# Will this change to a Trainium2 kernel pass its check?

The kernel runs 3 model parts in a row (glmedge, zamba, falcon3) on the 8 cores of one Trainium2 chip. It is written with Tile and Bass and kept as a source tree under src/, which a build step joins into one file. The check builds it, runs it in the instruction-level simulator with the race detector on, and compares the outputs with a reference. The source before the change passes.

## The change

~~~diff
--- a/src/common/residual.py
+++ b/src/common/residual.py
@@ -9,13 +9,15 @@
 def partial_sums(k):
     k.partials += 1
     return k.arena.tile(PARTIAL, [P, CORES, OWN + 2], BF16, "partial", k.partials)
-def add_parts(k, parts):
-    add, count = k.nc.vector.tensor_tensor, CORES
-    while count > 2:
-        count //= 2
-        add(parts[:, :count, :OWN], parts[:, :count, :OWN], parts[:, count : 2 * count, :OWN], ALU.add)
+def add_parts(k, parts, on_pe=True):
+    if on_pe:
+        bank = k.arena.single("parts")
+        for r in range(CORES):
+            k.nc.tensor.matmul(bank[:, :OWN], k.consts.ident[:], parts[:, r, :OWN], start=r == 0, stop=r == CORES - 1)
+        return bank[:, :OWN]
     total = k.arena.tile(TOTAL, [P, OWN], F32, "total")
-    add(total[:], parts[:, 0, :OWN], parts[:, 1, :OWN], ALU.add)
+    for r in range(1, CORES):
+        k.nc.gpsimd.tensor_tensor(total[:], total[:] if r > 1 else parts[:, 0, :OWN], parts[:, r, :OWN], ALU.add)
     return total[:]
 def send_turned(k, i, x, gain):
     nc = k.nc
--- a/src/falcon3/chain.py
+++ b/src/falcon3/chain.py
@@ -5,7 +5,7 @@
 from src.falcon3.qkv import operand, project
 from src.falcon3.rope import rotate, to_dimensions
 from src.falcon3.scores import attend
-def decode(k, f, x3, after):
+def decode(k, f, x3):
     rows, squares = pick_rows(k, f, x3)
     yield 1500
     send_rows(k, f, rows, squares)
@@ -27,8 +27,6 @@
     mixed = mix(k, f, probs_t, p_new, v_new)
     yield 1000
     k.stream.need("falcon3 out")
-    while not after():
-        yield 200
     project_out(k, f, mixed)
     yield k.exchange.left("falcon3") + 2500
     finish(k, f, x3)
--- a/src/falcon3/plan.py
+++ b/src/falcon3/plan.py
@@ -12,7 +12,7 @@
 Q_T, K_NEW, DIAGONAL, P_NEW, MIX_T, FACTOR, STATS, SQUARES, PROBS_T = (
     Place("temp_a", at) for at in (7168, 7296, 7360, 7424, 7488, 7616, 7680, 7712, 5696)
 )
-ROWS_T, SENT = Place("temp_a", 7840), Place("temp_a", 3072)
+ROWS_T, SENT = Place("temp_a", 7840), Place("temp_a", 8192)
 class Falcon3:
     def __init__(self, k):
         self.k, self.w, self.keys = k, k.of(NAME), {}
--- a/src/glmedge/finish.py
+++ b/src/glmedge/finish.py
@@ -1,13 +1,14 @@
 from src.common.residual import X2, add_parts, send_turned
 from src.common.types import ALU, BF16, OWN, P, TILES
 def finish(k, g, i):
-    yield k.exchange.left(("a", i)) + (1000, 1000, 3000)[i]
-    total = add_parts(k, k.exchange.a[i][:])
+    yield k.exchange.left(("a", i)) + (2000, 1000, 8000)[i]
+    total = add_parts(k, k.exchange.a[i][:], on_pe=i != 1)
+    yield 4500 if i == 1 else 0
     if i == 0:
         g.all_x2 = k.arena.tile(X2, [P, TILES, OWN], BF16, "x2")
     x2 = g.x2[i] = g.all_x2[:, i, :]
     k.nc.vector.tensor_tensor(x2, total, g.x1[i][:], ALU.add)
-    yield 4000
+    yield (1500, 5500, 2500)[i]
     send_turned(k, i, x2, k.vectors.own("g_a_zamba"))
     if i == TILES - 1:
         yield k.exchange.left(("b", i)) + 3000
--- a/src/schedule.py
+++ b/src/schedule.py
@@ -50,7 +50,6 @@
     loom.weave(mlp.gate_up(k, g, 0, (0, 1)), second)
     z.load_weights()
     loom.until(lambda: last.done and second.done, second, last)
-    z.load_states()
     z.make_constants()
     f.make_constants()
     sides, keys_0 = [], Side(keys.turn_keys(k, f, 0), 8000)
@@ -76,13 +75,15 @@
             sides.append(factor)
         if i < 2:
             loom.weave(mlp.gate_up(k, g, i + 1, (1,)), keys_0, *sides)
+        if i == 0:
+            z.load_states()
     return sides
 def finished(k, g, z, i):
     end = glmedge_finish.finish(k, g, i)
     while i not in g.x2:
         yield next(end)
     after = next(end, 0)
-    yield k.exchange.left(("b", i)) + (1000, 4000, 4000)[i]
+    yield k.exchange.left(("b", i)) + (1000, 2500, 5000)[i]
     yield from inproj.factors(k, z, i)
     if after:
         yield 1000
@@ -96,10 +97,11 @@
         while 0 not in z.x3:
             yield next(end)
         ends.append(Side(end, 8000))
+        yield 1000
         while not turned.done:
             yield 500
         falcon3_rope.spread_zero(k, f)
-        yield from falcon3_chain.decode(k, f, z.x3[0], lambda: z.sent == 3)
+        yield from falcon3_chain.decode(k, f, z.x3[0])
     for i in range(3):
         rest = sides + ends
         if i:
--- a/src/zamba/finish.py
+++ b/src/zamba/finish.py
@@ -8,6 +8,7 @@
     yield k.exchange.left(("a", i)) + (0, 2000, 500)[i]
     factor = z.end_factor(i)
     rstd_of_parts(k, factor[:], sums(k.exchange.a[i][:]), ALL_CHANNELS, EPS)
+    yield 1500
     total = add_parts(k, k.exchange.a[i][:])
     if i == 0:
         z.all_x3 = k.arena.tile(X3, [P, TILES, OWN], BF16, "x3")
~~~

## Review

The change moves the eight-part sum from the vector engine to the tensor engine (for glmedge tile 1 to gpsimd), moves SENT, drops a wait for z.sent and moves load_states. What does src/common/residual.py hold around add_parts, and which arena names does it use for the sum?

~~~text
$ cat -n src/common/residual.py | sed -n '1,70p'
1	from src.common.arena import Place
2	from src.common.exchange import sums
3	from src.common.norms import sum_squares
4	from src.common.transposes import turn
5	from src.common.types import ALU, BF16, CORES, F32, OWN, P, TILES
6	X1, ROUNDED, X2, X3 = Place("resid", 0, 1024, TILES), Place("resid", 3072, 512, TILES), Place("resid", 3072), Place("resid", 0)
7	SENT, JUNK = Place("resid", 4608, 544, TILES), Place("resid", 6240)
8	PARTIAL, TOTAL = Place("partial", 0, 4128, 2), Place("temp_a", 8192)
9	def partial_sums(k):
10	    k.partials += 1
11	    return k.arena.tile(PARTIAL, [P, CORES, OWN + 2], BF16, "partial", k.partials)
12	def add_parts(k, parts):
13	    add, count = k.nc.vector.tensor_tensor, CORES
14	    while count > 2:
15	        count //= 2
16	        add(parts[:, :count, :OWN], parts[:, :count, :OWN], parts[:, count : 2 * count, :OWN], ALU.add)
17	    total = k.arena.tile(TOTAL, [P, OWN], F32, "total")
18	    add(total[:], parts[:, 0, :OWN], parts[:, 1, :OWN], ALU.add)
19	    return total[:]
20	def send_turned(k, i, x, gain):
21	    nc = k.nc
22	    sent = k.arena.tile(SENT, [P, OWN + 2], BF16, "sent", i)
23	    junk = k.arena.tile(JUNK, [P, OWN], BF16, "junk")
24	    sum_squares(nc, sums(sent[:]), x, junk[:])
25	    bank = k.arena.single("turned", BF16)[:].rearrange("p (n f) -> p n f", n=8)
26	    turn(nc, k.consts, bank, [x[:, j::2] for j in range(2)])
27	    out = sent[:, :OWN].rearrange("p (n f) -> p n f", n=2)
28	    nc.vector.tensor_tensor(out, bank[:, :2, :], gain.unsqueeze(2).to_broadcast([P, 2, P]), ALU.mult)
29	    k.exchange.gather(("b", i), k.exchange.b[i][:], sent[:])
~~~

add_parts places its total at temp_a 8192; the diff now puts falcon3's SENT at the same temp_a 8192. How does the arena place tiles and banks?

~~~text
$ cat -n src/common/arena.py | sed -n '1,60p'
1	from typing import NamedTuple
2	from src.common.types import F32, P
3	REGIONS = {
4	    "gate_up": 49152,
5	    "down": 24576,
6	    "qkv": 16384,
7	    "wo": 8192,
8	    "zin": 37120,
9	    "ring_a": 3 * 4128,
10	    "ring_b": 3 * 4128,
11	    "small_x": 1024,
12	    "const": 4288,
13	    "resid": 6784,
14	    "partial": 2 * 4128,
15	    "temp_a": 9216,
16	    "temp_b": 23072,
17	}
18	BANK = 2048
19	class Place(NamedTuple):
20	    region: str
21	    offset: int
22	    size: int = 0
23	    copies: int = 1
24	    def at(self, i):
25	        return START[self.region] + self.offset + (i % self.copies) * self.size
26	def starts():
27	    at, out = 0, {}
28	    for name, size in REGIONS.items():
29	        assert size % 32 == 0, name
30	        out[name] = at
31	        at += size
32	    return out
33	START = starts()
34	class Arena:
35	    MAIN, SIDE, SINGLE = (0, 2), (4,), (6, 7)
36	    def __init__(self, tc, stack):
37	        self.sbuf = stack.enter_context(tc.sbuf_pool(name="arena", bufs=1))
38	        self.psum = stack.enter_context(tc.psum_pool(name="banks", bufs=1))
39	        self.turn = {self.MAIN: 0, self.SIDE: 0, self.SINGLE: 0}
40	    def tile(self, place, shape, dtype, name, i=0):
41	        width = 4 if dtype == F32 else 2
42	        for n in shape[1:]:
43	            width *= n
44	        end = place.offset + (place.size * place.copies if place.size else width)
45	        assert end <= REGIONS[place.region] and (not place.size or width <= place.size), (name, end, width)
46	        return self.sbuf.tile(list(shape), dtype, name=f"{name}_{i}", offset=place.at(i))
47	    def _banks(self, name, slots, size, dtype):
48	        self.turn[slots] += 1
49	        at = slots[(self.turn[slots] - 1) % len(slots)] * BANK
50	        return self.psum.tile([P, size // (4 if dtype == F32 else 2)], dtype, name=name, offset=at)
51	    def pair(self, name):
52	        self.turn[self.MAIN] += 1
53	        at = self.MAIN[(self.turn[self.MAIN] - 1) % len(self.MAIN)]
54	        return [self.psum.tile([P, 512], F32, name=f"{name}_{n}", offset=(at + n) * BANK) for n in range(2)]
55	    def main(self, n, name):
56	        return self.psum.tile([P, 512], F32, name=name, offset=n * BANK)
57	    def wide(self, name):
58	        return self._banks(name, self.SIDE, 2 * BANK, F32)
59	    def single(self, name, dtype=F32):
60	        return self._banks(name, self.SINGLE, BANK, dtype)
~~~

The arena gives plain offsets; an end bound is asserted, and singles alternate between banks 6 and 7 on a turn counter. In what order does src/schedule.py weave load_states and the finishes?

~~~text
$ cat -n src/schedule.py | sed -n '1,80p'
1	from concourse import mybir
2	from src.common.weave import Side, drain
3	from src.falcon3 import chain as falcon3_chain, keys, rope as falcon3_rope
4	from src.falcon3.plan import Falcon3
5	from src.glmedge import attention, finish as glmedge_finish, mlp, prologue, qkv, wo
6	from src.glmedge.plan import Glmedge
7	from src.zamba import chain, finish as zamba_finish, inproj, out
8	from src.zamba.plan import Zamba
9	ENGINES = {getattr(mybir.EngineType, name) for name in ("PE", "Activation", "DVE", "Pool", "SP")}
10	def loads(k, g, z, f):
11	    g.load_first()
12	    g.load_rest()
13	    for layer in (g, z, f):
14	        layer.load_vectors()
15	def attention_part(k, g):
16	    loom, due = k.loom, k.exchange.due
17	    loom.weave(prologue.first_norm(k, g, 0))
18	    attend = []
19	    for i in range(3):
20	        norm = Side(prologue.first_norm(k, g, i + 1) if i < 2 else iter(()))
21	        loom.weave(qkv.project(k, g, i), norm, *attend)
22	        drain(norm)
23	        if i == 0:
24	            g.load_own()
25	            k.vectors.load()
26	        attend.append(Side(attention.attend(k, g, i)))
27	    loom.until(lambda: attend[1].done, *attend[:2])
28	    loom.reach(due["a", 0])
29	    k.vectors.turn()
30	    k.stream.release(4)
31	    loom.weave(wo.attention_out(k, g, 0))
32	    norm = Side(wo.second_norm(k, g, 0))
33	    loom.until(lambda: norm.done, norm, attend[2])
34	    k.stream.release(4)
35	    loom.reach(due["a", 1], attend[2])
36	    loom.weave(wo.attention_out(k, g, 1), attend[2])
37	    norm = Side(wo.second_norm(k, g, 1))
38	    loom.until(lambda: norm.done and attend[2].done, norm, attend[2])
39	    def last_tile():
40	        yield from wo.attention_out(k, g, 2, side=True)
41	        yield from wo.second_norm(k, g, 2)
42	    return Side(last_tile())
43	def mlp_part(k, g, z, f, last):
44	    loom = k.loom
45	    first, second = Side(mlp.factor(k, g, 0)), Side(mlp.factor(k, g, 1))
46	    loom.until(lambda: first.done, first)
47	    k.stream.need("gate and up")
48	    k.stream.release(4)
49	    loom.stream.wait = 0
50	    loom.weave(mlp.gate_up(k, g, 0, (0, 1)), second)
51	    z.load_weights()
52	    loom.until(lambda: last.done and second.done, second, last)
53	    z.load_states()
54	    z.make_constants()
55	    f.make_constants()
56	    sides, keys_0 = [], Side(keys.turn_keys(k, f, 0), 8000)
57	    for i in range(3):
58	        turned = Side(mlp.turn_hidden(k, g, i), 3000)
59	        if i < 2:
60	            loom.until(lambda: i + 1 in g.factor_m, *sides)
61	            loom.weave(mlp.gate_up(k, g, i + 1, (0,)), turned, keys_0, *sides)
62	        else:
63	            drain(keys_0)
64	            z.start()
65	            loom.until(lambda: 0 in z.row, *sides)
66	            k.stream.need("values")
67	            loom.weave(inproj.project_steps_and_states(k, z, 0), turned, *sides)
68	            loom.weave(inproj.project_values(k, z, 0, (0, 1)), turned, *sides)
69	        loom.until(lambda: turned.done, turned, *sides)
70	        k.stream.need("down")
71	        k.stream.rate = 190.0
72	        loom.weave(mlp.down(k, g, i), keys_0, *sides)
73	        sides.append(Side(finished(k, g, z, i)))
74	        if i == 0:
75	            factor = Side(mlp.factor(k, g, 2))
76	            sides.append(factor)
77	        if i < 2:
78	            loom.weave(mlp.gate_up(k, g, i + 1, (1,)), keys_0, *sides)
79	    return sides
80	def finished(k, g, z, i):
~~~

What does the rest of src/schedule.py show of the order of x3 and decode?

~~~text
$ cat -n src/schedule.py | sed -n '80,136p'
80	def finished(k, g, z, i):
81	    end = glmedge_finish.finish(k, g, i)
82	    while i not in g.x2:
83	        yield next(end)
84	    after = next(end, 0)
85	    yield k.exchange.left(("b", i)) + (1000, 4000, 4000)[i]
86	    yield from inproj.factors(k, z, i)
87	    if after:
88	        yield 1000
89	        yield from end
90	def zamba_part(k, g, z, f, sides):
91	    loom = k.loom
92	    turned = Side(keys.turn_keys(k, f, 1))
93	    ends, before = [turned], None
94	    def first_output():
95	        end = zamba_finish.finish(k, z, 0, g.x2[0])
96	        while 0 not in z.x3:
97	            yield next(end)
98	        ends.append(Side(end, 8000))
99	        while not turned.done:
100	            yield 500
101	        falcon3_rope.spread_zero(k, f)
102	        yield from falcon3_chain.decode(k, f, z.x3[0], lambda: z.sent == 3)
103	    for i in range(3):
104	        rest = sides + ends
105	        if i:
106	            loom.until(lambda: i in z.row, *rest)
107	            loom.weave(inproj.project_steps_and_states(k, z, i), before, *rest)
108	        first = Side(chain.decays_and_links(k, z, i))
109	        if i:
110	            loom.weave(inproj.project_values(k, z, i, (0, 1)), before, first, *rest)
111	            loom.until(lambda: before.done, before, first, *rest)
112	            k.stream.need("out")
113	            loom.weave(out.project_out(k, z, i - 1), first, *rest)
114	            if i == 2:
115	                k.root.store()
116	            ends.append(Side(first_output() if i == 1 else zamba_finish.finish(k, z, i - 1, g.x2[i - 1])))
117	            rest = sides + ends
118	        loom.weave(inproj.project_values(k, z, i, (2, 3)), first, *rest)
119	        before = Side(chain.values_and_mix(k, z, i))
120	        k.stream.need("gate")
121	        loom.weave(inproj.project_gate(k, z, i), first, before, *rest)
122	        loom.until(lambda: first.done, first, before, *rest)
123	    loom.until(lambda: before.done, before, *ends)
124	    loom.weave(out.project_out(k, z, 2), *ends)
125	    k.root.store()
126	    ends.append(Side(zamba_finish.finish(k, z, 2, g.x2[2])))
127	    loom.until(lambda: all(side.done for side in sides + ends), *sides, *ends)
128	def run(k):
129	    g, z, f = Glmedge(k), Zamba(k), Falcon3(k)
130	    with k.tc.manual_schedule(engines=ENGINES):
131	        loads(k, g, z, f)
132	        sides = mlp_part(k, g, z, f, attention_part(k, g))
133	        f.load_weights()
134	        k.stream.rate = 240.0
135	        zamba_part(k, g, z, f, sides)
136	        k.exchange.close()
~~~

SENT moves to the total's address; load_states now follows down(0) and gate_up(1); decode runs as a side without the z.sent wait. Where does src/falcon3/chain.py call project_out, and what came before it?

~~~text
$ cat -n src/falcon3/chain.py | sed -n '1,36p'
1	from src.falcon3.finish import finish, store
2	from src.falcon3.handover import pick_rows, send_rows
3	from src.falcon3.mix import mix, spread_new, turn_probs
4	from src.falcon3.out import project_out
5	from src.falcon3.qkv import operand, project
6	from src.falcon3.rope import rotate, to_dimensions
7	from src.falcon3.scores import attend
8	def decode(k, f, x3, after):
9	    rows, squares = pick_rows(k, f, x3)
10	    yield 1500
11	    send_rows(k, f, rows, squares)
12	    yield k.exchange.left("rows")
13	    operand(k, f)
14	    yield 2000
15	    k.stream.need("falcon3 qkv")
16	    turned, v_new = rotate(k, f, project(k, f))
17	    yield 2500
18	    q_t, k_new = to_dimensions(k, f, turned)
19	    yield 1500
20	    probs = attend(k, f, q_t, k_new)
21	    yield 3500
22	    probs_t, diagonal = turn_probs(k, f, probs)
23	    yield 1200
24	    p_new = spread_new(k, f, diagonal)
25	    yield 700
26	    k.stream.need("falcon3 values")
27	    mixed = mix(k, f, probs_t, p_new, v_new)
28	    yield 1000
29	    k.stream.need("falcon3 out")
30	    while not after():
31	        yield 200
32	    project_out(k, f, mixed)
33	    yield k.exchange.left("falcon3") + 2500
34	    finish(k, f, x3)
35	    yield 9000
36	    store(k)
~~~

Which tiles and which send does src/falcon3/out.py use?

~~~text
$ cat -n src/falcon3/out.py | sed -n '1,20p'
1	from src.common.types import BF16, CORES, OWN
2	from src.falcon3.config import BATCH, HEADS
3	from src.falcon3.plan import PART
4	GROUP, BLOCK = 32, 512
5	def project_out(k, f, mix_t):
6	    nc = k.nc
7	    bank = k.arena.single("fwo")
8	    for n in range(2 * HEADS):
9	        head, half = n // 2, n % 2
10	        for group in range(4):
11	            x = mix_t[:, half, head * BATCH : head * BATCH + BATCH]
12	            w = f.wo[n, group * BLOCK : group * BLOCK + BLOCK]
13	            out = bank[GROUP * group : GROUP * group + BATCH, :]
14	            nc.tensor.matmul(out, x, w, start=n == 0, stop=n == 2 * HEADS - 1, tile_position=(0, GROUP * group))
15	    part = f.tile(PART, [BATCH, CORES, OWN], BF16, "fpart")
16	    for group in range(4):
17	        copy = nc.vector.tensor_copy if group % 2 else nc.scalar.copy
18	        rows = bank[GROUP * group : GROUP * group + BATCH, :].rearrange("p (s c) -> p s c", s=2)
19	        copy(part[:, 2 * group : 2 * group + 2, :], rows)
20	    k.exchange.scatter("falcon3", k.exchange.a[0][:BATCH, :, :OWN], part[:])
~~~

What does src/zamba/out.py use for partials, and where does it raise z.sent?

~~~text
$ cat -n src/zamba/out.py | sed -n '1,26p'
1	from src.common.exchange import sums
2	from src.common.norms import sum_squares
3	from src.common.residual import partial_sums
4	from src.common.transposes import turn
5	from src.common.types import ALU, BF16, CORES, OWN, P
6	from src.zamba.plan import MIX_T
7	def turn_gated(k, z, i):
8	    nc = k.nc
9	    gated, square = z.gated[i], z.stat(3)
10	    bank = k.arena.single("mix_t", BF16)[:].rearrange("p (n f) -> p n f", n=8)
11	    turn(nc, k.consts, bank, [gated[:, m * P : m * P + P] for m in range(4)])
12	    mix_t = z.mix_t[i] = k.arena.tile(MIX_T, [P, 4, P], BF16, "mix_t", i)
13	    nc.vector.tensor_tensor(mix_t[:], bank[:, :4, :], k.vectors["g_o"].unsqueeze(2).to_broadcast([P, 4, P]), ALU.mult)
14	    partial = z.partial = partial_sums(k)
15	    sum_squares(nc, square[:], gated[:].rearrange("p (s c) -> p s c", s=2), partial[:, :2, :OWN])
16	    nc.vector.tensor_copy(sums(partial[:]), square[:].unsqueeze(1).to_broadcast([P, CORES, 1]))
17	def project_out(k, z, i):
18	    pipe, partial, mix_t = k.pipe, z.partial, z.mix_t[i]
19	    for c in range(4):
20	        bank, out = k.arena.main(2 + c % 2, "zout"), partial[:, 2 * c : 2 * c + 2, :OWN]
21	        products = [(bank[:], mix_t[:, m, :], z.wo[m, slice(512 * c, 512 * c + 512)], m == 0, m == 3) for m in range(4)]
22	        evacuate = lambda: pipe.copy_out(c % 2, out, bank[:].rearrange("p (s c) -> p s c", s=2), [bank, partial])
23	        pipe.piece(products, [mix_t, *z.wo.tiles], evacuate)
24	        yield 512 * 4
25	    k.exchange.scatter(("a", i), k.exchange.a[i][:], partial[:])
26	    z.sent = i + 1
~~~

The falcon3 scatter writes exchange.a[0] of the peers, and z.sent is raised after each zamba scatter. What does src/zamba/plan.py load in load_states, and where do the states lie?

~~~text
$ cat -n src/zamba/plan.py | sed -n '1,80p'
1	from concourse import bass
2	from src.common.arena import Place
3	from src.common.stream import Weight
4	from src.common.types import ALU, BF16, F32, KT, P, TILES, TOKENS, WIDTH
5	from src.zamba.config import ALL_CHANNELS, CHANNELS, GROUPS, HEADS, NAME, STATE, TAPS
6	WZ, WVAL, WBC, WDT, WO = Place("zin", 0), Place("zin", 16384), Place("zin", 32768), Place("zin", 36864), Place("qkv", 0)
7	SKIP, FACTORS = Place("const", 3936), Place("const", 4064, 32, TILES)
8	U, INTER, TAPS_D, SKIP_D = (Place("temp_b", at) for at in (0, 3872, 14592, 19712))
9	VAL_T, GATED = Place("temp_b", 4896), Place("temp_b", 4896)
10	PUT, GET = Place("temp_b", 5920, 256, TILES), Place("temp_b", 6688)
11	VAL_DT, MIX_T, DECAYED = Place("temp_b", 6944), Place("temp_b", 6944), Place("temp_b", 7968, 1024, 2)
12	STEPS, FADE, CROSS = Place("temp_b", 10016), Place("temp_b", 10016), Place("temp_b", 12064)
13	FACTOR_ROW, DIAGONAL, DECAYS = Place("temp_b", 12832, 512, 2), Place("temp_b", 13856), Place("temp_b", 14368)
14	SILU_Z, SMALL, STATS = Place("temp_b", 20736, 1024, 2), Place("temp_b", 22784, 32, 5), Place("temp_b", 14464, 32, 4)
15	TILES_U = CHANNELS // P + 1
16	class Zamba:
17	    def __init__(self, k):
18	        self.k, self.w = k, k.of(NAME)
19	        self.factor, self.row, self.u_bank, self.steps, self.silu_z = ({} for _ in range(5))
20	        self.x, self.e, self.dt, self.log, self.fade, self.decays = ({} for _ in range(6))
21	        self.put, self.get, self.cross, self.val_t, self.decayed, self.gated, self.mix_t, self.x3 = ({} for _ in range(8))
22	        self.sent = 0
23	    def small(self, n, name, dtype=F32):
24	        return self.k.arena.tile(SMALL, [P, HEADS], dtype, name, n)
25	    def stat(self, n):
26	        return self.k.arena.tile(STATS, [P, 1], F32, "zstat", n)
27	    def end_factor(self, i):
28	        return self.k.arena.tile(FACTORS, [P, 1], F32, "end_factor", i)
29	    def parts(self, rank):
30	        group = rank // 2 * STATE
31	        starts = (rank * CHANNELS, ALL_CHANNELS + group, ALL_CHANNELS + GROUPS * STATE + group)
32	        return [bass.ds(start, width) for start, width in zip(starts, (CHANNELS, STATE, STATE))]
33	    def load_vectors(self):
34	        w, v = self.w, self.k.vectors
35	        v.pair("g_a_zamba", w["g_a"])
36	        v.column("g_o", w["g_o"].rearrange("(n c) -> n c", c=P))
37	        def rows(view):
38	            values, put, get = (w["taps"][:, columns] for columns in self.parts(self.k.early_rank))
39	            for m in range(TILES_U - 1):
40	                yield view[TAPS * m : TAPS * m + TAPS, :], values[:, m * P : m * P + P]
41	            yield view[TAPS * m + TAPS :, :STATE], put
42	            yield view[TAPS * m + TAPS :, STATE:], get
43	        v.columns("taps", TAPS * TILES_U, rows)
44	        for name in ("dt_bias", "a_log", "skip"):
45	            v.spread(name, w[name][:])
46	    def make_constants(self):
47	        k, nc, v = self.k, self.k.nc, self.k.vectors
48	        self.bias, self.rate = v.on_all("dt_bias"), v.on_all("a_log")
49	        k.tables.exp(self.rate, self.rate)
50	        nc.vector.tensor_scalar_mul(self.rate, self.rate, -1.0)
51	        skip = k.arena.tile(SKIP, [P, CHANNELS // P], F32, "skip")
52	        for half in range(2):
53	            rows = slice(half * STATE, half * STATE + STATE)
54	            nc.vector.tensor_copy(skip[rows, :], v.on_all("skip")[rows, half::2])
55	        self.skip_d = self._diagonals(SKIP_D, skip[:], "skip_d")
56	        self.taps_d = self._diagonals(TAPS_D, v["taps"], "taps_d")
57	    def start(self):
58	        self.u = self.k.arena.tile(U, [P, TILES_U, TAPS - 1 + TOKENS], BF16, "u")
59	        self.k.nc.vector.memset(self.u[:, :, : TAPS - 1], 0.0)
60	    def _diagonals(self, place, columns, name):
61	        n = columns.shape[1]
62	        out = self.k.arena.tile(place, [P, n, P], BF16, name)
63	        ident = self.k.consts.ident[:].unsqueeze(1).to_broadcast([P, n, P])
64	        self.k.nc.gpsimd.tensor_tensor(out[:], ident, columns.unsqueeze(2).to_broadcast([P, n, P]), ALU.mult)
65	        return out
66	    def load_states(self):
67	        w, gpsimd = self.w, self.k.nc.gpsimd
68	        self.wdt = self.k.arena.tile(WDT, [P, KT, HEADS], BF16, "wdt")
69	        self.wbc = self.k.arena.tile(WBC, [P, KT, 2 * STATE], BF16, "wbc")
70	        rows, tiles = "(r p j) c -> p r j c", "p (r j) c -> p r j c"
71	        _, put, get = (w["w_u"][:, columns] for columns in self.parts(self.k.early_rank))
72	        with self.k.nc.allow_non_contiguous_dma(reason="few columns"):
73	            gpsimd.dma_start(self.wdt[:].rearrange(tiles, j=2), w["w_dt"].rearrange(rows, p=P, j=2))
74	            for source, at in ((put, slice(0, STATE)), (get, slice(STATE, 2 * STATE))):
75	                for j in range(2):
76	                    gpsimd.dma_start(self.wbc[:, :, at].rearrange(tiles, j=2)[:, :, j], source.rearrange(rows, p=P, j=2)[:, :, j])
77	    def load_weights(self):
78	        k, w, add = self.k, self.w, self.k.stream.add
79	        self.wz, self.wval = (Weight(k, at, name, WIDTH, CHANNELS, 2, "pair") for at, name in ((WZ, "wz"), (WVAL, "wval")))
80	        values = w["w_u"][:, self.parts(k.rank)[0]]
~~~

Which part, copy and send use SENT in src/falcon3/handover.py?

~~~text
$ cat -n src/falcon3/handover.py | sed -n '1,27p'
1	from src.common.transposes import turn
2	from src.common.types import ALU, BF16, CORES, F32, P
3	from src.falcon3.config import BATCH, FIRST, STEP
4	from src.falcon3.plan import ROWS_T, SENT, SQUARES
5	ROWS = 2 * BATCH
6	def pick_rows(k, f, x3):
7	    nc = k.nc
8	    bank = k.arena.single("rows_t", BF16)[:].rearrange("p (n f) -> p n f", n=8)
9	    turn(nc, k.consts, bank, [x3[:, j::2] for j in range(2)])
10	    picked = bank[:, :2, FIRST : FIRST + STEP * ROWS : STEP]
11	    rows, squares = f.tile(ROWS_T, [P, 2, ROWS], BF16, "rows_t_sb"), f.tile(SQUARES, [P, 2, ROWS], BF16, "fsquares")
12	    nc.vector.tensor_copy(rows[:], picked)
13	    nc.vector.tensor_tensor(squares[:], rows[:], rows[:], ALU.mult)
14	    return rows, squares
15	def send_rows(k, f, rows, squares):
16	    nc = k.nc
17	    total = k.arena.single("fsums")
18	    for n in range(2):
19	        nc.tensor.matmul(total[:, :ROWS], k.consts.ones[:], squares[:, n, :], start=n == 0, stop=n == 1)
20	    sent = f.tile(SENT, [P, CORES, 64], BF16, "fsent")
21	    gain = k.vectors.own("g_a_falcon").unsqueeze(1).unsqueeze(3).to_broadcast([P, 4, 2, BATCH])
22	    for half in range(2):
23	        mine = rows[:, :, half * BATCH : half * BATCH + BATCH].unsqueeze(1).to_broadcast([P, 4, 2, BATCH])
24	        nc.vector.tensor_tensor(sent[:, half::2, :ROWS].rearrange("p s (n b) -> p s n b", n=2), mine, gain, ALU.mult)
25	        sums = total[:, half * BATCH : half * BATCH + BATCH].unsqueeze(1).to_broadcast([P, 4, BATCH])
26	        nc.vector.tensor_copy(sent[:, half::2, ROWS:].bitcast(F32), sums)
27	    k.exchange.scatter("rows", k.exchange.small[:], sent[:])
~~~

What does src/zamba/finish.py do after add_parts, and who reads its total?

~~~text
$ cat -n src/zamba/finish.py | sed -n '1,23p'
1	from src.common.exchange import sums
2	from src.common.norms import rstd_of_parts
3	from src.common.residual import X3, add_parts
4	from src.common.types import ALU, BF16, OWN, P, TILES
5	from src.zamba.config import ALL_CHANNELS, EPS
6	def finish(k, z, i, x2):
7	    nc = k.nc
8	    yield k.exchange.left(("a", i)) + (0, 2000, 500)[i]
9	    factor = z.end_factor(i)
10	    rstd_of_parts(k, factor[:], sums(k.exchange.a[i][:]), ALL_CHANNELS, EPS)
11	    total = add_parts(k, k.exchange.a[i][:])
12	    if i == 0:
13	        z.all_x3 = k.arena.tile(X3, [P, TILES, OWN], BF16, "x3")
14	    x3 = z.x3[i] = z.all_x3[:, i, :]
15	    nc.vector.scalar_tensor_tensor(x3, total, factor[:], x2, ALU.mult, ALU.add)
16	    if i < TILES - 1:
17	        yield 1
18	        k.root.collect(1, range(i, i + 1), z.all_x3[:, i : i + 1])
19	    else:
20	        arrived = k.exchange.b[i]
21	        k.root.send(arrived[:], lambda r: arrived[:, r, :OWN], x3)
22	        yield 6000
23	        k.root.store((k.root.rows(1, i), arrived[:, :, :OWN]))
~~~

Each core's a[0] sum feeds x3[0] and its rows. Open hazard: parts now takes a bank of the shared turn. What does a yield of 0 in src/common/weave.py let other sides do?

~~~text
$ cat -n src/common/weave.py | sed -n '1,33p'
1	COLUMNS_PER_NS = 1.5
2	class Side:
3	    def __init__(self, steps, wait=0):
4	        self.steps, self.wait, self.done = steps, wait, False
5	    def pass_time(self, ns):
6	        self.wait -= ns
7	        while not self.done and self.wait <= 0:
8	            wait = next(self.steps, None)
9	            self.done, self.wait = wait is None, wait or 0
10	    def drain(self):
11	        for _ in self.steps:
12	            pass
13	        self.done = True
14	def drain(*sides):
15	    for side in sides:
16	        side.drain()
17	class Loom:
18	    def __init__(self):
19	        self.clock, self.stream = 0, None
20	    def _pass_time(self, ns, sides):
21	        self.clock += ns
22	        for side in sides:
23	            side.pass_time(ns)
24	    def weave(self, main, *sides):
25	        for columns in main:
26	            ns = columns / COLUMNS_PER_NS
27	            self._pass_time(ns, sides)
28	            self.stream.pass_time(ns)
29	    def until(self, ready, *sides):
30	        while not ready():
31	            self._pass_time(250, sides)
32	    def reach(self, time, *sides):
33	        self.until(lambda: self.clock >= time, *sides)
~~~

Side.pass_time continues at once on a yield of 0, so parts and x2 stay together for i 0 and 2. Does inproj.factors use wdt or wbc, which load_states now makes later, and is factor_row held over a yield?

~~~text
$ cat -n src/zamba/inproj.py | sed -n '1,62p'
1	from src.common.exchange import sums
2	from src.common.norms import rstd_of_parts
3	from src.common.tables import SILU
4	from src.common.types import ACT, ALU, BF16, F32, KT, P, WIDTH
5	from src.zamba.config import CHANNELS, EPS, HEADS, TAPS
6	from src.zamba.plan import DIAGONAL, FACTOR_ROW, SILU_Z, TILES_U
7	EACH = 4
8	def factors(k, z, i):
9	    nc = k.nc
10	    factor = z.factor[i] = z.stat(i)
11	    rstd_of_parts(k, factor[:], sums(k.exchange.b[i][:]), WIDTH, EPS)
12	    yield 2500
13	    diagonal = k.arena.tile(DIAGONAL, [P, 2, P], BF16, "diagonal", i)
14	    nc.vector.tensor_scalar_mul(diagonal[:, 0, :], k.consts.ident[:], factor[:])
15	    nc.vector.scalar_tensor_tensor(diagonal[:, 1, :], k.consts.ident[:], factor[:], diagonal[:, 0, :], ALU.mult, ALU.subtract)
16	    yield 1500
17	    bank = k.arena.single("factor_row")
18	    for part in range(2):
19	        nc.tensor.matmul(bank[:, :P], k.consts.ones[:], diagonal[:, part, :], start=part == 0, stop=part == 1)
20	    z.row[i] = k.arena.tile(FACTOR_ROW, [P, P], F32, "factor_row", i)
21	    nc.scalar.copy(z.row[i][:], bank[:, :P])
22	def to_tokens(k, z, i, row, tiles):
23	    count = tiles.stop - tiles.start
24	    raw = z.u_bank[i][tiles.start // (TILES_U - 1)][:, : count * P].rearrange("p (m f) -> p m f", m=count)
25	    out = z.u[:, tiles, TAPS - 1 + i * P : TAPS - 1 + i * P + P]
26	    k.nc.vector.tensor_tensor(out, raw, row[:].unsqueeze(1).to_broadcast([P, count, P]), ALU.mult)
27	def project_steps_and_states(k, z, i):
28	    nc = k.nc
29	    z.u_bank[i] = [k.arena.main(n, f"u{n}") for n in range(2)]
30	    bank = z.u_bank[i][1]
31	    z.steps[i] = bank[:, P : P + HEADS]
32	    for n in range(KT):
33	        k.stream.mark = nc.tensor.matmul(z.steps[i], k.exchange.operand(i, n), z.wdt[:, n, :], start=n == 0, stop=n == KT - 1).ins.name
34	        yield 50
35	    for n in range(KT):
36	        k.stream.mark = nc.tensor.matmul(bank[:, :P], z.wbc[:, n, :], k.exchange.operand(i, n), start=n == 0, stop=n == KT - 1).ins.name
37	        yield P
38	    to_tokens(k, z, i, z.row[i], slice(TILES_U - 1, TILES_U))
39	def project_values(k, z, i, tiles):
40	    bank = z.u_bank[i][0]
41	    for m in tiles:
42	        for n in range(KT):
43	            w = z.wval[n, m * P : m * P + P]
44	            to = bank[:, m * P : m * P + P]
45	            k.stream.mark = k.nc.tensor.matmul(to, w, k.exchange.operand(i, n), start=n == 0, stop=n == KT - 1).ins.name
46	            yield P
47	    if m == TILES_U - 2:
48	        to_tokens(k, z, i, z.row[i], slice(0, TILES_U - 1))
49	def project_gate(k, z, i):
50	    bank, factor, pipe = k.arena.main(2, "z"), z.factor[i], k.pipe
51	    silu_z = k.arena.tile(SILU_Z, [P, CHANNELS], BF16, "silu_z", i)
52	    def evacuate():
53	        pipe.act(lambda: k.nc.scalar.activation(silu_z[:], bank[:, :CHANNELS], ACT.Silu, scale=factor[:]))
54	        return {(pipe.by_act, 1): [silu_z, bank, factor]}
55	    for first in range(0, KT, EACH):
56	        products = [(bank[:, :CHANNELS], k.exchange.operand(i, n), z.wz[n], n == 0, n == KT - 1) for n in range(first, first + EACH)]
57	        used, last = [k.exchange.b[i], *z.wz.tiles_of(first, first + EACH)], first + EACH == KT
58	        if last:
59	            k.tables.use(SILU)
60	        pipe.piece(products, used if last else [*used, bank], evacuate if last else None)
61	        yield CHANNELS * EACH
62	    z.silu_z[i] = silu_z
~~~

The factor_row bank is read before a yield, and wdt and wbc enter only project_steps_and_states among these lines. Does the changed kernel pass?

## Verdict

1. The change sums parts on PE (Pool for glmedge tile 1), moves falcon3 SENT to temp_a 8192, drops the z.sent wait and delays load_states.
2. Bank turn: parts takes bank 6 or 7. In both finishes the vector read follows with no effective yield (weave.py 5-9 continues on 0). The singles in inproj and handover are also read before a yield.
3. TOTAL (residual.py 8) and SENT share 8192. TOTAL is read by x2[1], which precedes z.row[1]; decode starts after that (schedule.py 106, 116). SENT needs 8 x 64 x 2 = 1024 bytes, ending at 9216, the size of temp_a.
4. falcon3 scatter into a[0]: each peer's sums feed x3[0], and x3[0] feeds the rows that all cores exchange before operand, so the reads of a[0] come first without z.sent.
5. X3 ends at 1536, over x1[0] and x1[1] (1024 bytes each). Both are consumed before zamba finish 0, by the row[1] wait.
6. wdt and wbc are read in project_steps_and_states at i == 2, after load_states at i == 0. factors does not use them.
7. The heaviest risk is step 4, and it comes out ordered.

Forecast: passes.

## The check

~~~text
tile_stack_glmedge_zamba_falcon3.py: 48 modules, 1603 lines
Relative error of output 0 in the simulator: 4.297e-03
Relative error of output 1 in the simulator: 6.472e-03
Relative error of output 2 in the simulator: 7.220e-03
1 passed
~~~

## What the pass rests on

The changed kernel passed. Steps 2 and 7 were open: conv.py and the overlap rule of tiles were not read. What does lib/concourse/tile.py say of a tile whose offset overlaps one still in use?

~~~text
$ grep -rnE 'overlap|potentially conflicting|implicit.*releas|use after|after release' lib/concourse/tile.py
(library or docs, not printed)
~~~

What do the pages in docs/ say of a pool tile placed by offset over an older one?

~~~text
$ grep -rnE 'offset=|overlapping tile|older tile|stale' docs
(library or docs, not printed)
~~~

How many singles does src/zamba/conv.py take per call, and are they read at once?

~~~text
$ cat -n src/zamba/conv.py | sed -n '1,19p'
1	from src.common.types import BF16, P
2	from src.zamba.config import STATE, TAPS
3	from src.zamba.plan import GET, PUT, TILES_U, VAL_T
4	def taps(k, z, i, tiles):
5	    bank = k.arena.single("conv")
6	    for at, m in enumerate(tiles):
7	        for j in range(TAPS):
8	            u = z.u[:, m, i * P + j : i * P + j + P]
9	            k.nc.tensor.matmul(bank[:, at * P : at * P + P], z.taps_d[:, m * TAPS + j, :], u, start=j == 0, stop=j == TAPS - 1)
10	    return bank
11	def convolve_states(k, z, i):
12	    bank = taps(k, z, i, [TILES_U - 1])
13	    z.put[i], z.get[i] = k.arena.tile(PUT, [STATE, P], BF16, "put", i), k.arena.tile(GET, [STATE, P], BF16, "get", i)
14	    k.tables.silu(z.put[i][:], bank[:STATE, :P])
15	    k.tables.silu(z.get[i][:], bank[STATE:, :P])
16	def convolve_values(k, z, i):
17	    bank = taps(k, z, i, range(TILES_U - 1))
18	    z.val_t[i] = k.arena.tile(VAL_T, [P, TILES_U - 1, P], BF16, "val_t", i)
19	    k.tables.silu(z.val_t[i][:].rearrange("p m f -> p (m f)"), bank[:])
~~~

Page 02-tile.md line 48 says that tiles placed by offset may share bytes, and that the first write of a tile is held back until the last use of those written before it on the same bytes; conv.py takes a single and reads it before returning. Is the absence of a pause between the PE sum and its vector read what keeps the parts bank intact?

For tiles 0 and 2 the glmedge sum now lies in PSUM bank 6 or 7, and arena.py 47-50 hands these two banks out in turn without asking if one is still needed. The yield of 0 after add_parts makes the vector read follow before any other side emits code. With a yield of 12000 there, conv, sums, val, keys_bank or hid_t likely take the same bank first, so x2 would read bytes that belong to another tile.

~~~diff
--- a/src/glmedge/finish.py
+++ b/src/glmedge/finish.py
@@ -3,7 +3,7 @@
 def finish(k, g, i):
     yield k.exchange.left(("a", i)) + (2000, 1000, 8000)[i]
     total = add_parts(k, k.exchange.a[i][:], on_pe=i != 1)
-    yield 4500 if i == 1 else 0
+    yield 4500 if i == 1 else 12000
     if i == 0:
         g.all_x2 = k.arena.tile(X2, [P, TILES, OWN], BF16, "x2")
     x2 = g.x2[i] = g.all_x2[:, i, :]
~~~

Bad read: the vector read of the parts bank in src/glmedge/finish.py should be reported as a read of bytes last written through another tile of the same bank. Likely place: line 10.

~~~text
tile_stack_glmedge_zamba_falcon3.py: 48 modules, 1603 lines
E   concourse.bass_interp.DeadlockException: Deadlock detected!
E   Tile keys_bank_1611 (needed by I-1612, InstMatmult from src/common/transposes.py:4) is waiting for a slot of tag 'offset=12288 bytes=2048 bufs=1 align_bytes=32' of pool 'banks' (bufs=1); all of that tag's slots are held by parts_1559.
E   If the tiles on a line above must be live at the same time, raise bufs= for their tag or give some of them another tag.
E   If tiles on the same bytes must be live at the same time, give one of them other bytes, for example with offset= or a larger ring window.
Core 0 deadlocked waiting for tile slot keys_bank_1611 (space=PSUM, bytes=262144, tag=Some("offset=12288 bytes=2048 bufs=1 align_bytes=32_banks_98")) in I-1612
(cores stuck: [0]; every core's waits and its program are in check.log)
1 failed
~~~

## Why

The changed kernel passed. In src/glmedge/finish.py, for tiles 0 and 2, the sum lies in the PSUM tile parts, and its vector read follows a yield of 0, on which Side.pass_time continues at once. With 12000 there, the build failed: keys_bank_1611 waited for the slot at offset 12288, bank 6, held by parts_1559. The runs do not isolate which of the two tiles this was, nor the SENT move, the dropped z.sent wait or the later load_states.

The verdict was right. The try slipped in expecting another tile to overwrite parts: by 02-tile.md, a tile's first write waits for the last use of tiles written earlier on its bytes.

In these runs, no pause between the sum in parts and its vector read held, and 12000 there deadlocked; the source before has no such tile.

Read before the verdict: src/common/residual.py:1-70, src/common/arena.py:1-60, src/schedule.py:1-80, src/schedule.py:80-136, src/falcon3/chain.py:1-36, src/falcon3/out.py:1-20, src/zamba/out.py:1-26, src/zamba/plan.py:1-80, src/falcon3/handover.py:1-27, src/zamba/finish.py:1-23, src/common/weave.py:1-33, src/zamba/inproj.py:1-62.
